# Will this change to a Trainium2 kernel pass its check?

The kernel runs 4 model parts in a row (aimv2, gmlpb, mamba370, rnnt) on the 8 cores of one Trainium2 chip. It is written with Tile and Bass and kept as a source tree under src/, which a build step joins into one file. The check builds it, runs it in the instruction-level simulator with the race detector on, and compares the outputs with a reference. The source before the change passes.

## The change

~~~diff
--- a/src/aimv2/dense.py
+++ b/src/aimv2/dense.py
@@ -1,4 +1,4 @@
-from src.aimv2.down import down_first
+from src.aimv2.down import first_out, first_sums
 from src.aimv2.gate_up import gate_up
 from src.aimv2.project import norm, project
 from src.common.dims import ACT, GELU, LN_EXP, SILU
@@ -35,7 +35,8 @@
         nc.scalar.preload_act_table_set(LN_EXP)
         copied[0].hold(nc.tensor, copied[1])
         k.dve.hold(nc.tensor, ready)
-        *_, ready = down_first(k, 0, k.bank[4])
+        first_sums(k, 0, k.bank[4])
+        ready = first_out(k, 0, k.bank[4])
         turn.tiles([k.bank[b] for b in (5, 7, 3, 6)])
         warm(k, k.bank[0], 4)
         ready = dense_in.norm_in(k, ready, [k.bank[4]])
--- a/src/aimv2/down.py
+++ b/src/aimv2/down.py
@@ -1,33 +1,29 @@
 from src.common.dims import ABC, ALU, D
 from src.common.section import finished
-def down_first(k, n, bank, between=1):
-    nc, pe, dve = k.nc, k.pe, k.dve
-    for f in range(22):
+TILES = 22
+def first_sums(k, n, bank, lo=0, hi=TILES, last_use=False):
+    nc = k.nc
+    for f in range(lo, hi):
         k.stream.ready(nc.tensor, f"down{n}{f // 8}")
-        last = nc.tensor.matmul(bank[0:ABC, :], k["hid"][:, f, 0:ABC], k[f"down{n}{f // 8}"][:, f % 8, :], start=f == 0, stop=f == 21)
-        if f == 21:
-            c = pe(last)
-            for j in range(3):
-                k.stream.release(f"down{n}{j}", pe, c, last=False)
-            pe.hold(nc.vector, c)
-            cols = slice(512 * n, 512 * n + 512)
-            c = dve(nc.vector.tensor_tensor(k["y0_0"][:, cols], bank[0:ABC, :], k["x1_0"][:, cols], ALU.add))
-            finished(k, "y0_0", (dve, c))
-        if f % between == between - 1:
-            yield c if f == 21 else None
-def down_rest(k, bank):
-    nc, pe, dve = k.nc, k.pe, k.dve
-    for f in range(22):
+        last = nc.tensor.matmul(bank[0:ABC, :], k["hid"][:, f, 0:ABC], k[f"down{n}{f // 8}"][:, f % 8, :], start=f == 0, stop=f == TILES - 1)
+    return k.pe(last)
+def first_out(k, n, bank):
+    k.pe.hold(k.nc.vector)
+    cols = slice(512 * n, 512 * n + 512)
+    c = k.dve(k.nc.vector.tensor_tensor(k["y0_0"][:, cols], bank[0:ABC, :], k["x1_0"][:, cols], ALU.add))
+    finished(k, "y0_0", (k.dve, c))
+    return c
+def rest_sums(k, bank):
+    nc = k.nc
+    for f in range(TILES):
         for n in range(2):
             k.stream.ready(nc.tensor, f"down{n}{f // 8}")
-            last = nc.tensor.matmul(bank[D * n:D * n + D, :], k["hid"][:, f, ABC:ABC + D], k[f"down{n}{f // 8}"][:, f % 8, :], start=f == 0, stop=f == 21)
-        if f == 21:
-            c = pe(last)
-            for n in range(2):
-                for j in range(3):
-                    k.stream.release(f"down{n}{j}", pe, c)
-            pe.hold(nc.vector, c)
-            finished(k, "y0_1", (dve, dve(nc.vector.tensor_tensor(k["y0_1"][:], bank[:], k["x1_1"][:], ALU.add))))
-        if f % 2:
-            yield
+            last = nc.tensor.matmul(bank[D * n:D * n + D, :], k["hid"][:, f, ABC:ABC + D], k[f"down{n}{f // 8}"][:, f % 8, :], start=f == 0, stop=f == TILES - 1)
+    c = k.pe(last)
+    for n in range(2):
+        for j in range(3):
+            k.stream.release(f"down{n}{j}", k.pe, c)
+def rest_out(k, bank):
+    k.pe.hold(k.nc.vector)
+    finished(k, "y0_1", (k.dve, k.dve(k.nc.vector.tensor_tensor(k["y0_1"][:], bank[:], k["x1_1"][:], ALU.add))))
 
--- a/src/gmlpb/dense_out.py
+++ b/src/gmlpb/dense_out.py
@@ -1,4 +1,4 @@
-from src.aimv2.down import down_first
+from src.aimv2.down import first_sums
 from src.common.dims import ABC, ALU
 from src.common.feed import warm
 from src.common.section import finished, section
@@ -28,6 +28,5 @@
         warm(k, k.bank[4], 8)
         finished(k, "send4", (dve, norm_in(k, c, k.bank[6])))
         tap_diagonals(k)
-        for _ in down_first(k, 1, k.bank[4], 22):
-            pass
+        first_sums(k, 1, k.bank[7], 10)
 
--- a/src/gmlpb/spatial.py
+++ b/src/gmlpb/spatial.py
@@ -1,5 +1,5 @@
+from src.aimv2.down import first_sums
 from src.common.dims import ABC
-from src.common.feed import warm
 from src.common.section import behind, finished, section
 from src.gmlpb.config import TILE
 def spatial(k):
@@ -26,5 +26,5 @@
         for b in range(4):
             finished(k, f"bank{b}", (pe, pe.n), copied[b])
         behind(k)
-        warm(k, k.bank[4], 10)
+        first_sums(k, 1, k.bank[7], 0, 10)
 
--- a/src/mamba370/mix.py
+++ b/src/mamba370/mix.py
@@ -8,6 +8,7 @@
         k, nc = self.k, self.k.nc
         bank = self.banks[h % 2]
         k.act.hold(nc.tensor, self.exp[h - 2][1] if h > 1 else self.rows)
+        k.dve.hold(nc.tensor, self.columns)
         c = k.pe(nc.tensor.matmul(bank[:], k["heads"][:, h:h + 1].to_broadcast([12, 128]), k["run3"][:], start=True, stop=True))
         self.scaled[h] = (bank, c)
     def fade(self, h):
--- a/src/mamba370/project.py
+++ b/src/mamba370/project.py
@@ -5,7 +5,7 @@
     nc, recv, hT = k.nc, k["recv4"], k["mhT"]
     k.pool(nc.gpsimd.memset(k["pre"][:, :, 0:4], 0.0))
     ready = []
-    for t, (engine, lane) in enumerate(((nc.vector, k.dve), (nc.scalar, k.act), (nc.vector, k.dve), (nc.gpsimd, k.pool))):
+    for t, (engine, lane) in enumerate(((nc.vector, k.dve), (nc.scalar, k.act), (nc.vector, k.dve), (nc.scalar, k.act))):
         copy = engine.copy if engine is nc.scalar else engine.tensor_copy
         ready.append((lane, lane(copy(hT[:, t, 0:480].rearrange("p (i c j) -> p i c j", i=STEPS, c=CORES), recv[:, :, t, 0:A].rearrange("p c (i j) -> p i c j", i=STEPS)))))
     ready.append((k.dve, k.dve(nc.vector.tensor_copy(hT[:, :, 480:512].rearrange("p k (c j) -> p k c j", c=CORES), recv[:, :, :, A:AB].rearrange("p c k j -> p k c j")))))
--- a/src/mamba370/sequence.py
+++ b/src/mamba370/sequence.py
@@ -1,10 +1,11 @@
-from src.aimv2.down import down_rest
-from src.common.feed import Feed, warm
+from src.aimv2.down import first_out, rest_sums
+from src.common.feed import warm
 from src.common.section import behind, finished, section
 from src.mamba370 import link
 from src.mamba370.mix import Mix
 from src.mamba370.project import Project, in_order
 from src.mamba370.steps import running_sum, softplus, step_sizes
+from src.rnnt.loads import biases
 EXP = "exp_and_others"
 def sequence(k):
     nc = k.nc
@@ -12,15 +13,19 @@
         p = Project(k, k.bank[1:3], k.bank[3:5])
         for lane, c in in_order(k):
             lane.hold(nc.tensor, c)
-        ready = step_sizes(k, k.bank[7])
+        ready = step_sizes(k, k.bank[6])
         k.pe.hold(nc.sync)
-        k.stream.issue("mwo10")
+        k.stream.issue("rback0")
         nc.scalar.preload_act_table_set(EXP)
         p.tile(2, nc.vector, k.dve)
         ready = softplus(k, ready)
+        k.dve.hold(nc.sync, first_out(k, 1, k.bank[7]))
+        rows = biases(k, k.io[0])
+        k.stream.issue("mwo10")
         p.tile(3, nc.scalar, k.act)
         p.tile(0, nc.vector, k.dve)
-        mix = Mix(k, k.bank[5:7], running_sum(k, ready, k.bank[7], k.bank[0]))
+        mix = Mix(k, [k.bank[5], k.bank[6]], running_sum(k, ready, k.bank[6], k.bank[0]))
+        k.pool.hold(nc.tensor)
         p.conv(2)
         p.tile(1, nc.scalar, k.act)
         mix.spread(0)
@@ -54,7 +59,8 @@
         mix.join(3)
         mix.product(3, vd)
         end = mix.finish(1, nc.vector, k.dve)
+        finished(k, ["rrow", "bo", "bmd"], (k.io[0], rows))
         finished(k, "send5", (k.dve, end), (k.pool, first))
         behind(k)
-        Feed(down_rest(k, k.bank[0])).drain()
+        rest_sums(k, k.bank[0])
 
--- a/src/rnnt/last.py
+++ b/src/rnnt/last.py
@@ -1,29 +1,27 @@
+from src.aimv2.down import rest_out
 from src.common.dims import LN_EXP, SIGMOID
 from src.common.feed import Feed, warm
 from src.common.section import behind, finished, section
 from src.mamba370 import own
 from src.rnnt.drive import drive
-from src.rnnt.loads import biases
 from src.rnnt.loop import loop
 from src.rnnt.mlp import mlp, residual, statistics
 def last(k):
     nc = k.nc
     with section(k, "last"):
-        rows = biases(k, k.io[2])
         padded = k.pool(nc.gpsimd.memset(k["trC"][:], 0.0))
         nc.scalar.preload_act_table_set(LN_EXP)
         gained, squared = own.gains_out(k)
+        rest_out(k, k.bank[0])
         k.dve.hold(nc.sync, gained[0])
         k.stream.issue("mwo11")
-        first = Feed(own.w_out(k, 0, gained, lambda: k.act.hold(nc.vector, scale), k.bank[0]))
+        first = Feed(own.w_out(k, 0, gained, lambda: k.act.hold(nc.vector, scale), k.bank[2]))
         first.take(4)
         scale = own.sums(k, squared, k.bank[1])
         nc.scalar.preload_act_table_set(SIGMOID)
         first.drain()
         ready = k.dve.n
-        k.io[2].hold(nc.tensor, rows)
         ready = drive(k, ready)
-        k.io[2].hold(nc.vector, rows)
         k.pool.hold(nc.vector, padded)
         k.stream.issue("rup0")
         k.stream.issue("rdn0")
--- a/src/rnnt/plan.py
+++ b/src/rnnt/plan.py
@@ -2,7 +2,7 @@
 from src.common.dims import A, BF16, F32, STEPS
 from src.rnnt.config import DIM, GATES
 PLAN = {
-    "rrow": (W + 16896, [1, GATES], BF16),
+    "rrow": (W, [1, GATES], BF16),
     "rxT": (W + 41760, [128, 4, A], BF16),
     "drive": (W + 42272, [A, 3, DIM], BF16),
     "trT": (W + 45344, [128, STEPS + 1, 128], BF16),
@@ -11,8 +11,8 @@
     "hb": (W + 49184, [128, 128], BF16),
     **{n: (W + 49440 + 512 * i, [128, 128], F32) for i, n in enumerate(("rg", "zg", "ng", "rn", "rn2", "zh", "omz", "nt"))},
     "trC": (W + 53536, [128, 4, 64], BF16),
-    "bo": (W + 19968, [128, 128], BF16),
-    "bmd": (W + 20224, [128, 128], BF16),
+    "bo": (W + 3072, [128, 128], BF16),
+    "bmd": (W + 3328, [128, 128], BF16),
     "x3": (W + 54048, [128, 2, 128], F32),
     "rhn": (W + 55072, [128, 2, 128], BF16),
     "rhT": (W + 55584, [128, 4, 64], BF16),
--- a/src/schedule.py
+++ b/src/schedule.py
@@ -37,8 +37,9 @@
     exchange.send(k, (k["recv4"][:], k["send4"][:], "R p q l -> S p R q l"))
     sequence(k)
     exchange.send(k, (k["recv5"][:], k["send5"][:], "R p S f l -> S p R f l"))
-    y1, first, rest = outputs.gather(k, ("y1_all", k["y1"][:]), ("y0_first", k["y0_0"][:]), ("y0_rest", k["y0_1"][:]))
+    y1, first = outputs.gather(k, ("y1_all", k["y1"][:]), ("y0_first", k["y0_0"][:]))
     last(k)
+    rest, = outputs.gather(k, ("y0_rest", k["y0_1"][:]))
     outputs.store(k, outs[1], y1, ABC)
     y2, = outputs.gather(k, ("y2_all", k["y2"][:]))
     outputs.store(k, outs[0], first, ABC)
~~~

## Review

The diff moves bank 7 to the down1 sums, reorders waits, and loads rrow, bo and bmd earlier. From the sequence.py hunk: which banks, lanes and stream tiles does the section use, and in what order, before and after the inserted lines?

~~~text
$ cat -n src/mamba370/sequence.py | sed -n '1,62p'
1	from src.aimv2.down import down_rest
2	from src.common.feed import Feed, warm
3	from src.common.section import behind, finished, section
4	from src.mamba370 import link
5	from src.mamba370.mix import Mix
6	from src.mamba370.project import Project, in_order
7	from src.mamba370.steps import running_sum, softplus, step_sizes
8	EXP = "exp_and_others"
9	def sequence(k):
10	    nc = k.nc
11	    with section(k, "mamba_sequence"):
12	        p = Project(k, k.bank[1:3], k.bank[3:5])
13	        for lane, c in in_order(k):
14	            lane.hold(nc.tensor, c)
15	        ready = step_sizes(k, k.bank[7])
16	        k.pe.hold(nc.sync)
17	        k.stream.issue("mwo10")
18	        nc.scalar.preload_act_table_set(EXP)
19	        p.tile(2, nc.vector, k.dve)
20	        ready = softplus(k, ready)
21	        p.tile(3, nc.scalar, k.act)
22	        p.tile(0, nc.vector, k.dve)
23	        mix = Mix(k, k.bank[5:7], running_sum(k, ready, k.bank[7], k.bank[0]))
24	        p.conv(2)
25	        p.tile(1, nc.scalar, k.act)
26	        mix.spread(0)
27	        p.conv(3)
28	        mix.fade(0)
29	        mix.spread(1)
30	        p.conv(0)
31	        got, copied = link.links(k, [(k.dve, p.u[3]), (k.act, mix.rows), *p.evac.values()], [k.bank[1], k.bank[2], k.bank[0]])
32	        p.conv(1)
33	        k.dve.hold(nc.tensor, mix.columns)
34	        p.gate(0, k.bank[7])
35	        mix.spread(2)
36	        mix.fade(1)
37	        mix.join(0)
38	        k.dve.hold(nc.tensor, got)
39	        k.act.hold(nc.tensor, copied)
40	        vd = link.values(k, p.u[1], k.bank[1])
41	        mix.acc = k.bank[3:5]
42	        mix.product(0, vd)
43	        mix.fade(2)
44	        mix.spread(3)
45	        mix.join(1)
46	        mix.product(1, vd)
47	        mix.fade(3)
48	        p.gate(1, k.bank[2])
49	        k.stream.release("wf", k.pe, k.pe.n)
50	        mix.join(2)
51	        first = mix.finish(0, nc.gpsimd, k.pool)
52	        mix.product(2, vd)
53	        warm(k, k.bank[0], 4)
54	        mix.join(3)
55	        mix.product(3, vd)
56	        end = mix.finish(1, nc.vector, k.dve)
57	        finished(k, "send5", (k.dve, end), (k.pool, first))
58	        behind(k)
59	        Feed(down_rest(k, k.bank[0])).drain()
~~~

Sequence.py lines 12 to 59 show bank 7 used by step_sizes, running_sum and p.gate(0), and lines 12 to 14 hold the tensor engine on in_order. Following the project.py hunk, the question is which lanes in_order returns and what Project's tile, conv and gate wait for, now that one hT copy moves from the pool lane to the act lane.

~~~text
$ cat -n src/mamba370/project.py | sed -n '1,80p'
1	from src.common.dims import A, AB, ACT, ALU, CORES, STEPS
2	from src.common.lanes import Ring
3	from src.mamba370.config import VAL, Z
4	def in_order(k):
5	    nc, recv, hT = k.nc, k["recv4"], k["mhT"]
6	    k.pool(nc.gpsimd.memset(k["pre"][:, :, 0:4], 0.0))
7	    ready = []
8	    for t, (engine, lane) in enumerate(((nc.vector, k.dve), (nc.scalar, k.act), (nc.vector, k.dve), (nc.gpsimd, k.pool))):
9	        copy = engine.copy if engine is nc.scalar else engine.tensor_copy
10	        ready.append((lane, lane(copy(hT[:, t, 0:480].rearrange("p (i c j) -> p i c j", i=STEPS, c=CORES), recv[:, :, t, 0:A].rearrange("p c (i j) -> p i c j", i=STEPS)))))
11	    ready.append((k.dve, k.dve(nc.vector.tensor_copy(hT[:, :, 480:512].rearrange("p k (c j) -> p k c j", c=CORES), recv[:, :, :, A:AB].rearrange("p c k j -> p k c j")))))
12	    return ready
13	class Project:
14	    def __init__(self, k, banks, conv_banks):
15	        self.k, self.ring, self.conv_ring, self.evac, self.turned = k, Ring(banks), Ring(conv_banks), {}, 0
16	        self.u, self.last = {}, {}
17	    def dense(self, bank, lo, m):
18	        k = self.k
19	        for kt in range(4):
20	            last = k.nc.tensor.matmul(bank[0:m, :], k["wf"][:, kt, lo:lo + m], k["mhT"][:, kt, :], start=kt == 0, stop=kt == 3)
21	        return k.pe(last)
22	    def tile(self, f, engine, lane):
23	        k, bank = self.k, self.ring.take(self.k.nc.tensor)
24	        c = self.dense(bank, VAL + 128 * f, 128)
25	        k.pe.hold(engine, c)
26	        copy = engine.copy if engine is k.nc.scalar else engine.tensor_copy
27	        n = lane(copy(k["pre"][:, f, 4:516], bank[:]))
28	        self.ring.give((lane, n))
29	        self.evac[f] = (lane, n)
30	    def conv(self, f):
31	        k, nc, bank = self.k, self.k.nc, self.conv_ring.take(self.k.nc.tensor)
32	        lane, n = self.evac[f]
33	        lane.hold(nc.tensor, n)
34	        for j in range(4):
35	            last = nc.tensor.matmul(bank[:], k["dtap"][:, 4 * f + j, :], k["pre"][:, f, 1 + j:513 + j], start=j == 0, stop=j == 3)
36	        self.u[f] = self.silu(k["u"][:, f, :], bank, k.pe(last))
37	        self.conv_ring.give((k.dve, self.u[f]))
38	    def gate(self, f, bank):
39	        c = self.dense(bank, Z + 128 * f, 128)
40	        return self.silu(self.k["zs"][:, f, :], bank, c)
41	    def silu(self, out, bank, ready):
42	        k, th = self.k, self.k[f"th{self.turned % 2}"]
43	        k.pe.hold(k.nc.scalar, ready)
44	        k.dve.hold(k.nc.scalar, self.last.get(self.turned % 2, 0))
45	        c = k.act(k.nc.scalar.activation(th[:], bank[:], ACT.Tanh))
46	        k.act.hold(k.nc.vector, c)
47	        self.last[self.turned % 2] = n = k.dve(k.nc.vector.scalar_tensor_tensor(out, th[:], 1.0, bank[:], ALU.add, ALU.mult))
48	        self.turned += 1
49	        return n
~~~

Project.py line 6 puts the pre memset on the pool lane, and conv, lines 30 to 35, reads pre without a wait of its own on the pool lane; the removed pool copy of hT used to carry that order to the tensor engine. Sequence's hunk adds k.pool.hold(nc.tensor). From the diff's Mix change: what do mix.columns, rows, spread and the constructor wait for?

~~~text
$ cat -n src/mamba370/mix.py | sed -n '1,75p'
1	from src.common.dims import A, AB, ACT, ALU, CORES, STEPS
2	from src.mamba370.config import BEHIND, HEAD
3	class Mix:
4	    def __init__(self, k, banks, sums):
5	        self.k, self.banks, (self.rows, self.columns) = k, banks, sums
6	        self.scaled, self.read, self.exp, self.joined = {}, {}, {}, {}
7	    def spread(self, h):
8	        k, nc = self.k, self.k.nc
9	        bank = self.banks[h % 2]
10	        k.act.hold(nc.tensor, self.exp[h - 2][1] if h > 1 else self.rows)
11	        c = k.pe(nc.tensor.matmul(bank[:], k["heads"][:, h:h + 1].to_broadcast([12, 128]), k["run3"][:], start=True, stop=True))
12	        self.scaled[h] = (bank, c)
13	    def fade(self, h):
14	        k, nc, rc, i = self.k, self.k.nc, self.k["runc"], h % 2
15	        bank, c = self.scaled[h]
16	        k.pe.hold(nc.vector, c)
17	        k.dve.hold(nc.vector, self.columns)
18	        k.dve.hold(nc.scalar, self.columns)
19	        if h:
20	            k.act.hold(nc.vector, self.exp[h - 1][0])
21	        for a in range(4):
22	            last = nc.vector.tensor_scalar(k["dg"][:, a, :], bank[:, 128 * a:128 * a + 128], rc[:, a, h:h + 1], 0.0, ALU.add, ALU.min)
23	        n = k.dve(last)
24	        k.pe.hold(nc.scalar, c)
25	        k.dve.hold(nc.scalar, max(n, self.joined.get(h - 2, 0)))
26	        diag = k.act(nc.scalar.activation(k[f"fdd{i}"][:], k["dg"][:], ACT.Exp))
27	        for a, (lo, cols) in enumerate(BEHIND):
28	            last = nc.scalar.activation(k[f"fdo{i}"][:, lo:lo + cols], bank[:, 128 * a + 128:512], ACT.Exp, bias=rc[:, a, h:h + 1])
29	        self.exp[h] = (diag, k.act(last))
30	    def join(self, h):
31	        k, nc, i = self.k, self.k.nc, h % 2
32	        k.act.hold(nc.vector, self.exp[h][1])
33	        if h > 1:
34	            k.pe.hold(nc.vector, self.read[h - 2])
35	        k.dve(nc.vector.tensor_tensor(k[f"ltd{i}"][:], k[f"fdd{i}"][:], k["gtd"][:], ALU.mult))
36	        self.joined[h] = k.dve(nc.vector.tensor_tensor(k[f"lto{i}"][:], k[f"fdo{i}"][:], k["gto"][:], ALU.mult))
37	    def product(self, h, ready):
38	        k, nc, i = self.k, self.k.nc, h % 2
39	        out = self.acc[h // 2][HEAD * i:HEAD * i + HEAD, :]
40	        k.dve.hold(nc.tensor, max(self.joined[h], ready))
41	        for a in range(4):
42	            last = nc.tensor.matmul(out[:, 128 * a:128 * a + 128], k["vd"][:, a, h, :], k[f"ltd{i}"][:, a, :], start=a == 0, stop=False, skip_group_check=True)
43	            if a < 3:
44	                lo, cols = BEHIND[a]
45	                last = nc.tensor.matmul(out[:, 128 * a + 128:512], k["vd"][:, a, h, :], k[f"lto{i}"][:, lo:lo + cols], start=False, stop=a == 2, skip_group_check=True)
46	        self.read[h] = k.pe(last)
47	    def finish(self, f, engine, lane):
48	        k, nc, mix, send, zs = self.k, self.k.nc, self.k["mix"], self.k["send5"], self.k["zs"]
49	        k.pe.hold(nc.vector, self.read[2 * f + 1])
50	        if f:
51	            k.pool.hold(nc.vector)
52	        c = k.dve(nc.vector.scalar_tensor_tensor(mix[:], k["u"][:, f, :], k["skip"][:, f:f + 1], self.acc[f][:], ALU.mult, ALU.add))
53	        k.dve.hold(engine, c)
54	        view = lambda t: t.rearrange("p (i c j) -> p c i j", i=STEPS, c=CORES)
55	        lane(engine.tensor_tensor(send[:, :, f, 0:A].rearrange("p c (i j) -> p c i j", i=STEPS), view(mix[:, 0:480]), view(zs[:, f, 0:480]), ALU.mult))
56	        view = lambda t: t.rearrange("p (c j) -> p c j", c=CORES)
57	        return lane(engine.tensor_tensor(send[:, :, f, A:AB], view(mix[:, 480:512]), view(zs[:, f, 480:512]), ALU.mult))
~~~

Sequence.py passes bank 6 instead of bank 7 to step_sizes and running_sum while Mix also gets bank 6. From that hunk: which engines write and read the bank handed to step_sizes and running_sum in src/mamba370/steps.py, and what orders the last of those reads before later tensor writes?

~~~text
$ cat -n src/mamba370/steps.py | sed -n '1,60p'
1	from src.common.dims import ACT, ALU, BF16
2	from src.mamba370.config import DT, T
3	def wide(t):
4	    return t.unsqueeze(1).to_broadcast([128, 4, 4])
5	def step_sizes(k, bank):
6	    nc, pe, act, dve = k.nc, k.pe, k.act, k.dve
7	    xb, ab = k["xb"], k["ab"]
8	    for r in range(4):
9	        for kt in range(4):
10	            last = nc.tensor.matmul(bank[:, 4 * r:4 * r + 4], k["mhT"][:, kt, 128 * r:128 * r + 128], k["wf"][:, kt, DT:DT + 4], start=kt == 0, stop=kt == 3)
11	    pe.hold(nc.vector, pe(last))
12	    c = dve(nc.vector.tensor_tensor(xb[:], bank[:, 0:16].rearrange("p (r h) -> p r h", r=4), wide(k["hdt"][:, 0, :]), ALU.add))
13	    dve.hold(nc.scalar, c)
14	    for func, extra in ((ACT.Abs, {}), (ACT.Exp, {"scale": -1.0}), (ACT.Ln, {"bias": 1.0})):
15	        act.hold(nc.scalar)
16	        c = act(nc.scalar.activation(ab[:], (xb if func is ACT.Abs else ab)[:], func, **extra))
17	    return c
18	def softplus(k, ready):
19	    nc, dve = k.nc, k.dve
20	    xb, ab, da, dt = k["xb"], k["ab"], k["da"], k["dtc"]
21	    k.act.hold(nc.vector, ready)
22	    dve(nc.vector.scalar_tensor_tensor(dt[:], xb[:], 0.0, ab[:], ALU.max, ALU.add))
23	    dve.hold(nc.vector)
24	    return dve(nc.vector.scalar_tensor_tensor(da[:], dt[:], -1.0, wide(k["hf"][:]), ALU.mult, ALU.mult))
25	def running_sum(k, ready, bank, row_bank):
26	    nc, pe, act, dve = k.nc, k.pe, k.act, k.dve
27	    da, runp, parts = k["da"][:].rearrange("p r h -> p (r h)"), k["runp"], k["parts"]
28	    dve.hold(nc.tensor, ready)
29	    nc.tensor.matmul(bank[:, 16:32], k["causalf"][:], da, start=True, stop=False, skip_group_check=True)
30	    for r in (3, 2, 1):
31	        last = nc.tensor.matmul(bank[:, 32 - 4 * r:32], k["onef"][:].to_broadcast([128, 128]), da[:, 0:4 * r], start=False, stop=r == 1, skip_group_check=True)
32	    pe.hold(nc.vector, pe(last))
33	    total = bank[:, 16:32].rearrange("p (r h) -> p r h", r=4)
34	    dve(nc.vector.tensor_copy(parts[:, :, 0:4], total))
35	    dve.hold(nc.vector)
36	    dve(nc.vector.tensor_tensor(runp[:], total, parts[:, :, 0:4], ALU.subtract))
37	    dve.hold(nc.vector)
38	    dve(nc.vector.tensor_copy(parts[:, :, 4:8], runp[:]))
39	    dve.hold(nc.vector)
40	    c = dve(nc.vector.tensor_tensor(parts[:, :, 8:12], runp[:], parts[:, :, 4:8], ALU.subtract))
41	    dve.hold(nc.tensor, c)
42	    rows = row_bank[:].bitcast(BF16)
43	    for r in range(4):
44	        last = nc.tensor.transpose(rows[0:12, 128 * r:128 * r + 128], parts[:, r, :], k["ident"][:])
45	    pe.hold(nc.scalar, pe(last))
46	    copied = act(nc.scalar.copy(k["run3"][:], rows[0:12, 0:T]))
47	    return copied, dve(nc.vector.tensor_scalar(k["runc"][:], total, -1.0, None, ALU.mult))
~~~

In steps.py line 47 the columns count is the last bank read of running_sum, and the new hold in spread waits for it before bank 6 is rewritten. From the down hunks, bank 7 now holds the down1 sums, begun in spatial and completed in dense_out, until sequence reads them, and bank 0 holds the rest sums from sequence to last. Which lines in src/gmlpb use banks in between?

~~~text
$ grep -rnE 'bank\[[0-9b:]|banks=|k\.bank\b|stream\.(issue|release)|def (issue|release|ready)' src/gmlpb
src/gmlpb/dense_in.py:69:        k.stream.release(f"win{j}", pe, pe.n)
src/gmlpb/dense_out.py:17:                k.stream.issue("mwo00")
src/gmlpb/dense_out.py:20:                last = nc.tensor.matmul(k.bank[5][0:ABC, :], prod[:, u, :], k[f"wout{h}"][:, u % 8, :], start=u == 0, stop=False)
src/gmlpb/dense_out.py:22:        c = pe(nc.tensor.matmul(k.bank[5][0:ABC, :], k["ones"][row, 0:ABC], k["brow"][row, 0:512], start=False, stop=True))
src/gmlpb/dense_out.py:24:            k.stream.release(f"wout{h}", pe, c)
src/gmlpb/dense_out.py:26:        c = dve(nc.vector.tensor_tensor(y[:], k.bank[5][0:ABC, :], k["y0_0"][:, 0:512], ALU.add))
src/gmlpb/dense_out.py:28:        warm(k, k.bank[4], 8)
src/gmlpb/dense_out.py:29:        finished(k, "send4", (dve, norm_in(k, c, k.bank[6])))
src/gmlpb/dense_out.py:31:        for _ in down_first(k, 1, k.bank[4], 22):
src/gmlpb/position.py:12:            k.stream.release(name, k.pool, c)
src/gmlpb/position.py:19:            ps, t = bank[:].bitcast(BF16)[0:ABC, 0:768].rearrange("p (c t) -> p c t", c=8), self.done
src/gmlpb/spatial.py:13:                ps = k.bank[2 * q + th]
src/gmlpb/spatial.py:20:                    k.stream.issue("down11")
src/gmlpb/spatial.py:29:        warm(k, k.bank[4], 10)
~~~

The diff also issues rback0 ahead of mwo10, lets rest_out read bank 0 from within last, and relocates rrow, bo and bmd near W. From those names: where are mwo10, wf and the stream's class declared, and which lines issue, release or read rback0, mwo10, wf, rrow, bo and bmd?

~~~text
$ grep -rnE 'rback|"mwo|"wf"|rrow|"bo"|"bmd"|class Stream|\bW = |W \+ ([0-9]{1,4}|1[0-9]{4}|20[0-9]{3}),|biases' src
src/aimv2/plan.py:8:    "wqkv": (W + 20480, [128, 8, 3, 128], BF16),
src/aimv2/plan.py:31:    "x1_1": (W + 4096, [128, 512], F32),
src/aimv2/plan.py:32:    "h2_0": (W + 6144, [ABC, DIM], BF16),
src/aimv2/plan.py:33:    "h2_1": (W + 8192, [128, 512], BF16),
src/aimv2/plan.py:34:    "h2T": (W + 9216, [128, 8, OWN], BF16),
src/aimv2/plan.py:35:    "y0_0": (W + 12352, [ABC, DIM], BF16),
src/aimv2/plan.py:36:    "y0_1": (W + 14400, [128, 512], BF16),
src/aimv2/plan.py:37:    "stats2": (W + 15424, [128, 16], F32),
src/common/stream.py:4:class Stream:
src/gmlpb/plan.py:5:WPP = [W + 12352, W + 13888, W + 16640, W + 18176, *(EXTRA + 1536 * i for i in range(4))]
src/gmlpb/plan.py:8:    "y1": (W + 15552, [ABC, DIM], BF16),
src/gmlpb/plan.py:9:    "wposT": (W + 20480, [ABC, CORES, T], BF16),
src/gmlpb/dense_out.py:17:                k.stream.issue("mwo00")
src/mamba370/project.py:20:            last = k.nc.tensor.matmul(bank[0:m, :], k["wf"][:, kt, lo:lo + m], k["mhT"][:, kt, :], start=kt == 0, stop=kt == 3)
src/mamba370/sequence.py:17:        k.stream.issue("mwo10")
src/mamba370/sequence.py:49:        k.stream.release("wf", k.pe, k.pe.n)
src/mamba370/plan.py:7:    "hn": (W + 16896, [AB, 512], BF16),
src/mamba370/plan.py:8:    "mjunk": (W + 17920, [AB, 512], BF16),
src/mamba370/plan.py:9:    "send4": (W + 18944, [128, 4, AB], BF16),
src/mamba370/plan.py:12:    "mhT": (W + 20448, [128, 4, T], BF16),
src/mamba370/plan.py:15:    "zs": (W + 9728, [128, 2, T], BF16),
src/mamba370/plan.py:28:    "fdo1": (W + 16896, [128, 768], BF16),
src/mamba370/plan.py:29:    "fdd1": (W + 18432, [128, 4, 128], BF16),
src/mamba370/plan.py:33:    "mix": (W + 6144, [128, T], F32),
src/mamba370/steps.py:10:            last = nc.tensor.matmul(bank[:, 4 * r:4 * r + 4], k["mhT"][:, kt, 128 * r:128 * r + 128], k["wf"][:, kt, DT:DT + 4], start=kt == 0, stop=kt == 3)
src/mamba370/own.py:34:            k.stream.ready(nc.tensor, f"mwo{n}{q // 8}")
src/mamba370/own.py:35:        last = nc.tensor.matmul(bank[0:AB, :], k["mg"][:, q, :], k[f"mwo{n}{q // 8}"][:, q % 8, :], start=q == 0, stop=q == 15)
src/mamba370/own.py:39:                k.stream.release(f"mwo{n}{h}", pe, c)
src/mamba370/weights.py:8:    nc, dve, wf, cols = k.nc, k.dve, k["wf"], column(k, "mamba370_g_a", 8)
src/mamba370/loads.py:11:W_IN = [("wzv", [128, 2, 8, 256], _zv), ("wpg", [128, 8, 260], _pg), ("wf", [128, 4, 772], None)]
src/mamba370/loads.py:12:W_OUT = [[(f"mwo{n}{h}", [128, 8, 512], _out(n, h)) for h in range(2)] for n in range(2)]
src/rnnt/drive.py:14:        c = pe(nc.tensor.matmul(ps[0:A, :], k["ones"][0:1, 0:A], k["rrow"][:, 512 * gate:512 * gate + 512], start=False, stop=True))
src/rnnt/last.py:6:from src.rnnt.loads import biases
src/rnnt/last.py:12:        rows = biases(k, k.io[2])
src/rnnt/last.py:17:        k.stream.issue("mwo11")
src/rnnt/loop.py:30:    k.stream.ready(nc.tensor, "rback0", "rback1")
src/rnnt/loop.py:39:                    w = k[f"rback{kt // 2}"][:, kt % 2, gate, 128 * g:128 * g + 128]
src/rnnt/loop.py:68:        k.stream.release(f"rback{h}", pe, pe.n)
src/rnnt/mlp.py:22:    dve(nc.vector.tensor_tensor(x3[:, h, :], k.bank[BANK[h]][:, 0:128], k["bo"][:], ALU.add))
src/rnnt/mlp.py:84:    dve(nc.vector.tensor_tensor(k["x3"][:], k["x3"][:], k["bmd"][:].unsqueeze(1).to_broadcast([128, 2, 128]), ALU.add))
(47 lines in all)
~~~

The greps gave src/common/stream.py as the home of Stream, bank 5, 6 and 4 as the banks named in dense_out, and mix at W+6144 as mamba's lowest listed tile; rrow's new W+0 owner stays unseen. From stream.issue("rback0") and the dropped release calls: how does Stream place tiles in slots, wait on releases, and treat issue order?

~~~text
$ cat -n src/common/stream.py | sed -n '1,60p'
1	from src.common.arena import RING, SLOT, SLOTS
2	from src.common.lanes import Lane
3	from src.common.section import finished
4	class Stream:
5	    def __init__(self, k, loads, slots):
6	        self.k, self.loads, self.next = k, loads, 0
7	        self.lane = [Lane(k.tc, f"slot{s}") for s in range(SLOTS)]
8	        self.slot = {load[0]: s for load, s in zip(loads, slots, strict=True)}
9	        self.holder, self.freed = {}, set()
10	        self.credit, self.arrival = {}, {}
11	        k.lanes += self.lane
12	        k.loose |= set(self.lane)
13	    def restart(self):
14	        self.credit, self.arrival = {}, {}
15	    def take(self, engine):
16	        name, shape, _ = self.loads[self.next]
17	        s = self.slot[name]
18	        old = self.holder.get(s)
19	        assert old is None or old in self.freed, f"{name} would overwrite {old}, which is still in use"
20	        for lane, count in self.credit.pop(s, ()):
21	            lane.hold(engine, count)
22	        self.holder[s] = name
23	        self.next += 1
24	        return self.k.place(name, RING + SLOT * s, shape)
25	    def issue(self, upto):
26	        k = self.k
27	        while upto not in self.holder.values() or self.holder[self.slot[upto]] != upto:
28	            name, _, parts = self.loads[self.next]
29	            t, lane = self.take(k.nc.sync), self.lane[self.slot[name]]
30	            for where, src in parts(k):
31	                lane.dma(k.nc.sync.dma_start(out=t[where], in_=src))
32	            self.arrival[name] = lane.n
33	            finished(k, name, (lane, lane.n))
34	    def ready(self, engine, *names):
35	        for name in names:
36	            if name in self.arrival:
37	                self.lane[self.slot[name]].hold(engine, self.arrival[name])
38	    def release(self, name, lane, count, last=True):
39	        s = self.slot[name]
40	        arrived = [(self.lane[s], self.arrival[name])] if name in self.arrival else []
41	        finished(self.k, name, *arrived, (lane, count))
42	        if last:
43	            self.credit[s] = ((lane, count),)
44	            self.freed.add(name)
~~~

The earlier grep was cut at 40 of 47 lines, so rnnt's plan stayed hidden; a tile placed at W itself did not match its pattern, which asks for W + n. From the plan hunk: which tiles in the plans lie in W to W+6144 or overlap y0_0 and y0_1, and which lines give the stream slots?

~~~text
$ grep -rnE '\(W, |\(W \+ (1?[0-9]{1,4}), \[|SLOT|ROOM|slots|Stream\(|"down[0-9]|"rback|f"down|f"rback' src
src/main.py:25:    k.stream = Stream(k, schedule.LOADS, schedule.SLOT)
src/aimv2/down.py:6:        k.stream.ready(nc.tensor, f"down{n}{f // 8}")
src/aimv2/down.py:7:        last = nc.tensor.matmul(bank[0:ABC, :], k["hid"][:, f, 0:ABC], k[f"down{n}{f // 8}"][:, f % 8, :], start=f == 0, stop=f == 21)
src/aimv2/down.py:11:                k.stream.release(f"down{n}{j}", pe, c, last=False)
src/aimv2/down.py:22:            k.stream.ready(nc.tensor, f"down{n}{f // 8}")
src/aimv2/down.py:23:            last = nc.tensor.matmul(bank[D * n:D * n + D, :], k["hid"][:, f, ABC:ABC + D], k[f"down{n}{f // 8}"][:, f % 8, :], start=f == 0, stop=f == 21)
src/aimv2/down.py:28:                    k.stream.release(f"down{n}{j}", pe, c)
src/aimv2/plan.py:7:    "hT": (W, [128, 8, T], BF16),
src/aimv2/plan.py:30:    "x1_0": (W, [ABC, DIM], F32),
src/aimv2/plan.py:31:    "x1_1": (W + 4096, [128, 512], F32),
src/aimv2/plan.py:32:    "h2_0": (W + 6144, [ABC, DIM], BF16),
src/aimv2/plan.py:33:    "h2_1": (W + 8192, [128, 512], BF16),
src/aimv2/plan.py:34:    "h2T": (W + 9216, [128, 8, OWN], BF16),
src/aimv2/plan.py:35:    "y0_0": (W + 12352, [ABC, DIM], BF16),
src/aimv2/plan.py:36:    "y0_1": (W + 14400, [128, 512], BF16),
src/aimv2/plan.py:37:    "stats2": (W + 15424, [128, 16], F32),
src/aimv2/dense.py:11:ISSUE = {1: "down01", 2: "win1", 3: "win0", 5: "wout1"}
src/aimv2/loads.py:14:DOWN = [[(f"down{n}{j}", [128, 8, 512], _down(n, j, cnt)) for j, cnt in enumerate((8, 8, 6))] for n in range(2)]
src/schedule.py:16:SLOT = [*range(14), 1,
src/common/arena.py:9:SLOT = 8 * KB
src/common/arena.py:10:SLOTS = 14
src/common/arena.py:11:EXTRA = RING + SLOT * SLOTS
src/common/stream.py:1:from src.common.arena import RING, SLOT, SLOTS
src/common/stream.py:5:    def __init__(self, k, loads, slots):
src/common/stream.py:7:        self.lane = [Lane(k.tc, f"slot{s}") for s in range(SLOTS)]
src/common/stream.py:8:        self.slot = {load[0]: s for load, s in zip(loads, slots, strict=True)}
src/common/stream.py:24:        return self.k.place(name, RING + SLOT * s, shape)
src/gmlpb/plan.py:8:    "y1": (W + 15552, [ABC, DIM], BF16),
src/gmlpb/spatial.py:20:                    k.stream.issue("down11")
src/mamba370/plan.py:7:    "hn": (W + 16896, [AB, 512], BF16),
src/mamba370/plan.py:8:    "mjunk": (W + 17920, [AB, 512], BF16),
src/mamba370/plan.py:9:    "send4": (W + 18944, [128, 4, AB], BF16),
src/mamba370/plan.py:15:    "zs": (W + 9728, [128, 2, T], BF16),
src/mamba370/plan.py:28:    "fdo1": (W + 16896, [128, 768], BF16),
src/mamba370/plan.py:29:    "fdd1": (W + 18432, [128, 4, 128], BF16),
src/mamba370/plan.py:33:    "mix": (W + 6144, [128, T], F32),
src/rnnt/loop.py:30:    k.stream.ready(nc.tensor, "rback0", "rback1")
src/rnnt/loop.py:39:                    w = k[f"rback{kt // 2}"][:, kt % 2, gate, 128 * g:128 * g + 128]
src/rnnt/loop.py:68:        k.stream.release(f"rback{h}", pe, pe.n)
src/rnnt/plan.py:5:    "rrow": (W + 16896, [1, GATES], BF16),
(42 lines in all)
~~~

Stream.take asserts that the slot's earlier holder was released with last=True, and issue loads every entry up to its name in LOADS order; x1_0 starts at W and x1_1 at W+4096, so rrow, bo and bmd land on x1_0. From src/schedule.py line 16: where do rback0, mwo10 and the down tiles stand in LOADS and SLOT, and in what order do gathers run?

~~~text
$ cat -n src/schedule.py | sed -n '1,54p'
1	from src.aimv2 import loads as aimv2_loads
2	from src.aimv2.attention import attention
3	from src.aimv2.dense import dense
4	from src.common import exchange, outputs, vectors
5	from src.common.dims import AB, ABC
6	from src.common.section import section
7	from src.gmlpb import loads as gmlpb_loads
8	from src.gmlpb.dense_out import dense_out
9	from src.gmlpb.spatial import spatial
10	from src.mamba370 import loads as mamba_loads
11	from src.mamba370.sequence import sequence
12	from src.rnnt.last import last
13	from src.rnnt import loads as rnnt_loads
14	LOADS = [*gmlpb_loads.POSITION, *aimv2_loads.FIRST, *mamba_loads.W_IN, *aimv2_loads.DOWN[0], *gmlpb_loads.W_IN, *gmlpb_loads.W_OUT,
15	         *aimv2_loads.DOWN[1], *mamba_loads.W_OUT[0], *rnnt_loads.GATES, *mamba_loads.W_OUT[1], *rnnt_loads.DENSE]
16	SLOT = [*range(14), 1,
17	        0, 2, 3,
18	        4, 5, 6,
19	        7, 8, 9, 10, 11,
20	        12, 13, 1,
21	        0, 2,
22	        7, 8, 9, 10,
23	        11, 3,
24	        7, 8, 0, 2, 11]
25	def run(k):
26	    outs = k.outs
27	    attention(k)
28	    turn = "R e S t -> S e R t"
29	    exchange.send(k, (k["recv1a"][:], k["send1a"][:], turn), (k["recv1b"][:], k["send1b"][:], turn))
30	    with section(k, "vectors"):
31	        vectors.turn(k, k.bank[4:6])
32	    dense(k)
33	    exchange.send(k, (k["recv2"][:], k["gvn"][:].rearrange("p (s f) -> p s f", s=8), "R t S f -> S t R f"))
34	    spatial(k)
35	    exchange.send(k, (k["recv3"][:], k["send3"][:], "R f S q t -> S f R q t"))
36	    dense_out(k)
37	    exchange.send(k, (k["recv4"][:], k["send4"][:], "R p q l -> S p R q l"))
38	    sequence(k)
39	    exchange.send(k, (k["recv5"][:], k["send5"][:], "R p S f l -> S p R f l"))
40	    y1, first, rest = outputs.gather(k, ("y1_all", k["y1"][:]), ("y0_first", k["y0_0"][:]), ("y0_rest", k["y0_1"][:]))
41	    last(k)
42	    outputs.store(k, outs[1], y1, ABC)
43	    y2, = outputs.gather(k, ("y2_all", k["y2"][:]))
44	    outputs.store(k, outs[0], first, ABC)
45	    outputs.store_last(k, outs[0], rest)
46	    outputs.store(k, outs[2], y2, AB)
47	    outputs.store_halves(k, outs[3], outputs.gather_halves(k, k["y3"]))
~~~

The stream credits a slot on a release with last=True; the dropped release for the first sums had last=False and gave no credit, while rest_sums still releases the down tiles at its pe count c. From the imports of section and finished in sequence.py: how does the kernel hand over memory between owners, and treat finished, behind and section ends?

~~~text
$ cat -n src/common/section.py | sed -n '1,75p'
1	from contextlib import contextmanager
2	@contextmanager
3	def section(k, name):
4	    for lane in k.lanes:
5	        lane.restart()
6	    k.stream.restart()
7	    k.used, k.early, done = {}, {}, {}
8	    with k.tc.tile_critical(name=name, done=done):
9	        yield
10	        ends = [(lane, lane.n) for lane in k.lanes if lane.n and lane not in k.loose]
11	        for tensor_name, tensor in k.used.items():
12	            for lane, count in k.early.get(tensor_name, ends):
13	                done.setdefault((lane.sem, count), []).append(tensor[:])
14	        for lane in k.lanes:
15	            if lane.n:
16	                done.setdefault((lane.sem, lane.n), [])
17	    k.used = None
18	def finished(k, names, *at):
19	    for n in [names] if isinstance(names, str) else names:
20	        k.early[n] = at
21	def behind(k):
22	    t = k["scrap"]
23	    k.dve(k.nc.vector.memset(t[0:1, 0:1], 0.0))
24	    k.act(k.nc.scalar.copy(t[32:33, 0:1], k["eps"][32:33, :]))
25	    if k.pool.n:
26	        k.pool.hold(k.nc.gpsimd)
27	        k.pool(k.nc.gpsimd.memset(t[64:65, 0:1], 0.0))
~~~

Section.py shows tiles handed over between sections by per-tile end counts, and schedule.py puts the rnnt GATES loads before mwo10. Open hazards: x1_0 read by first_out in sequence, x1_1 read by rest_out in last, and rrow placed on x1_0. From mamba370's plan.py in the grep: which of its tiles lie within W to W+6144, or over y0_1 at W+14400?

~~~text
$ cat -n src/mamba370/plan.py | sed -n '1,60p'
1	from src.common.arena import EXTRA, RECV
2	from src.common.arena import WORK as W
3	from src.common.dims import AB, BF16, CORES, F32
4	from src.mamba370.config import DIM, T
5	PLAN = {
6	    "dtap": (W + 41728, [128, 16, 128], BF16),
7	    "hn": (W + 16896, [AB, 512], BF16),
8	    "mjunk": (W + 17920, [AB, 512], BF16),
9	    "send4": (W + 18944, [128, 4, AB], BF16),
10	    "mstats": (W + 64896, [128, 8], F32),
11	    "recv4": (RECV + 8704, [128, CORES, 4, AB], BF16),
12	    "mhT": (W + 20448, [128, 4, T], BF16),
13	    "pre": (W + 24544, [128, 4, 516], BF16),
14	    "u": (W + 28672, [128, 4, T], BF16),
15	    "zs": (W + 9728, [128, 2, T], BF16),
16	    **{n: (EXTRA + 64 * i, [128, 4, 4], F32) for i, n in enumerate(("xb", "ab", "da", "runp"))},
17	    "parts": (EXTRA + 256, [128, 4, 12], BF16),
18	    "run3": (W + 47872, [12, T], BF16),
19	    "th0": (W + 49920, [128, T], BF16),
20	    "th1": (W + 50944, [128, T], BF16),
21	    "runc": (W + 51968, [128, 4, 4], F32),
22	    "dtc": (W + 52032, [128, 4, 4], F32),
23	    "vd": (W + 52096, [128, 4, 4, 64], BF16),
24	    "gtd": (W + 54144, [128, 4, 128], BF16),
25	    "gto": (W + 55168, [128, 768], BF16),
26	    "fdd0": (W + 56704, [128, 4, 128], BF16),
27	    "fdo0": (W + 57728, [128, 768], BF16),
28	    "fdo1": (W + 16896, [128, 768], BF16),
29	    "fdd1": (W + 18432, [128, 4, 128], BF16),
30	    "dg": (W + 59264, [128, 4, 128], F32),
31	    **{f"ltd{i}": (W + 61312 + 1024 * i, [128, 4, 128], BF16) for i in range(2)},
32	    **{f"lto{i}": (W + (63360 if i == 0 else 8192), [128, 768], BF16) for i in range(2)},
33	    "mix": (W + 6144, [128, T], F32),
34	    "send5": (EXTRA + 6144, [128, CORES, 2, AB], BF16),
35	    "recv5": (RECV + 12800, [128, CORES, 2, AB], BF16),
36	    "mg": (W + 24576, [128, 16, AB], BF16),
37	    "sq": (W + 26624, [128, 16, AB], BF16),
38	    "y2": (W + 22528, [AB, DIM], BF16),
39	}
~~~

Mamba370's plan shows no tile within W to W+6144 and none over y0_1, so x1_0 and x1_1 survive there. Two points from the diff stay open: the queue behind biases(k, k.io[0]), since the added hold on first_out's count is on the sync engine, and bank 0 in last. Which lines give the io lanes and k.place?

~~~text
$ grep -rnE 'def biases|dma_start|\bio\[|\bio =|\.io\b|def place|BANK =|BANKS|bank\[0\]|def hold|def drive|ps = |"rback|f"rback\{?[a-z]?\}?", \[|\.hold\(nc\.tensor, ready\)|rows\[' src
src/aimv2/norm.py:14:        k.io[i].hold(nc.scalar)
src/aimv2/norm.py:24:        k.io[i].hold(nc.vector)
src/aimv2/project.py:52:    view, c = flip(k, k.bank[0], h1[:], 128, 4)
src/aimv2/dense.py:18:        rows = constants(k, k.io[0])
src/aimv2/dense.py:37:        k.dve.hold(nc.tensor, ready)
src/aimv2/dense.py:40:        warm(k, k.bank[0], 4)
src/aimv2/dense.py:45:        k.io[0].hold(nc.tensor, rows)
src/aimv2/dense.py:46:        k.io[0].hold(nc.vector, rows)
src/aimv2/attention.py:22:        ga, w, own_lane, vector_lane = k.io[TILES], k.io[TILES + 1:TILES + 4], k.io[TILES + 4], k.io[TILES + 5]
src/aimv2/attention.py:26:                ga.dma(nc.sync.dma_start(out=k["garows"][:], in_=k.ins["aimv2_g_a"].rearrange("(k p) -> k p", p=128)))
src/aimv2/attention.py:30:        k.pool.hold(nc.tensor, ready)
src/aimv2/loads.py:16:    k.io[i].dma(k.nc.sync.dma_start(out=k[f"xt{i}"][:], in_=k.ins["aimv2_x"][128 * i:128 * i + 128, :]))
src/aimv2/loads.py:18:    lane.dma(k.nc.sync.dma_start(out=k["wqkv"][:, :, i, :], in_=k.ins[f"aimv2_w_{'qkv'[i]}"].rearrange("(k p) n -> p k n", p=128)))
src/aimv2/loads.py:23:    lane.dma(nc.gpsimd.dma_start(out=abc[0:A, :], in_=x[0:480, :].rearrange("(i r) f -> i r f", i=10)[:, bass.ds(pid * 6, 6), :]))
src/aimv2/loads.py:25:        lane.dma(nc.gpsimd.dma_start(out=out, in_=x[lo:hi, :][bass.ds(pid * n, n), :]))
src/aimv2/loads.py:27:        lane.dma(nc.gpsimd.dma_start(out=d[D * n:D * n + D, :], in_=x[768:1280, 512 * n:512 * n + 512][bass.ds(pid * D, D), :]))
src/aimv2/loads.py:28:        lane.dma(nc.gpsimd.dma_start(out=k["gm_1"][D * n:D * n + D, :], in_=g[512 * n:512 * n + 512].partition_broadcast(D)))
src/aimv2/loads.py:29:    lane.dma(nc.gpsimd.dma_start(out=k["gm_0"][:], in_=g.partition_broadcast(ABC)))
src/aimv2/attend.py:49:    def place(self, b):
src/aimv2/attend.py:53:        ps = bank[:].bitcast(BF16)
src/aimv2/gate_up.py:13:    dve.hold(nc.tensor, ready)
src/common/kit.py:23:        self.io = [Lane(tc, f"io{i}") for i in range(16)]
src/common/kit.py:24:        self.lanes = [*self.engine_lanes, *self.io]
src/common/kit.py:25:        self.loose = set(self.io)
src/common/kit.py:26:    def place(self, name, offset, shape, dtype=BF16):
src/common/outputs.py:10:    start = k.nc.sync.dma_start
src/common/outputs.py:24:            k.nc.sync.dma_start(out=rows, in_=g[:, 0:30, :].rearrange("c (i j) f -> c i (j f)", j=SEQ))
src/common/outputs.py:28:            k.nc.sync.dma_start(out=out[768:1280, 512 * n:512 * n + 512].rearrange("(c r) f -> c r f", c=8), in_=g[:, D * n:D * n + D, :])
src/common/arena.py:18:    def place(self, name, offset, shape, dtype=BF16):
src/common/stream.py:31:                lane.dma(k.nc.sync.dma_start(out=t[where], in_=src))
src/common/lanes.py:12:    def hold(self, engine, count=None):
src/common/vectors.py:22:    start, pid = nc.gpsimd.dma_start, nc.gpsimd.partition_id()
src/common/vectors.py:26:            lane.dma(start(out=rows[lo:lo + src.shape[0], :], in_=src))
src/common/vectors.py:29:        lane.dma(start(out=rows[lo + 4 * f:lo + 4 * f + 4, :], in_=taps[:, bass.ds(pid * 256 + 128 * f, 128)]))
src/common/vectors.py:30:        lane.dma(start(out=rows[lo + 8 + 4 * f:lo + 12 + 4 * f, :], in_=taps[:, 2048 + 128 * f:2176 + 128 * f]))
src/common/flips.py:4:    ps = bank[:].bitcast(BF16).rearrange("p (t n) -> p t n", n=step)
src/gmlpb/dense_in.py:23:    k.dve.hold(nc.tensor, ready)
src/gmlpb/dense_in.py:26:        ps = banks[j]
src/gmlpb/dense_in.py:58:        ps = banks[g]
src/gmlpb/loads.py:22:    row, start = k["brow"], nc.sync.dma_start
(73 lines in all)
~~~

The last grep printed 40 of 73 lines and did not show the queue behind biases or the rnnt banks; of place and hold it printed the def lines, not the bodies. These stay open. Project.py lines 6 and 30 to 35, with the new pool hold, close the hazard on pre. Does the check on the changed kernel show a failure at an open point?

## Verdict

1. The change splits the down sums across sections, moves rrow, bo and bmd onto x1_0, and issues rback0 first.
2. pre: project.py line 6 zeroes columns 0:4 on pool; conv (lines 30-35) has no wait of its own on the pool lane. The removed pool hT copy ordered that memset through sequence.py line 14. The new pool hold stands before conv(2), the first conv, so this closes.
3. Bank 6: steps.py line 47 reads it last and returns columns; the new spread hold waits for that. Bank 7: the columns count comes after first_out on dve, and spread's new hold waits for it before gate(0).
4. Stream: first_sums drops its release, but rest_sums releases with a later pe count. GATES precede mwo10 in LOADS, so issue order holds.
5. x1_0 and x1_1: mamba370/plan.py puts nothing in W to W+6144. first_out reads x1_0, and the sync engine waits for it before biases. That covers rrow if biases loads on sync, which is likely but unseen, as is how place treats the overlay inside one section: both open.
6. Bank 0: rest_out reads it in last, and w_out moves to bank 2. drive receives dve's count taken after rest_out, likely its guard; most of its body is unseen, so open. A zero pe count is likely harmless, since project.py line 44 can hold on 0.
7. The heaviest risk is the queue behind biases; the explicit sync hold makes it likely safe. The kernel likely passes.

Forecast: passes.

## The check

~~~text
tile_stack_aimv2_gmlpb_mamba370_rnnt.py: 51 modules, 1928 lines
Relative error of output 0 in the simulator: 3.386e-03
Relative error of output 1 in the simulator: 5.303e-03
Relative error of output 2 in the simulator: 7.127e-03
Relative error of output 3 in the simulator: 8.396e-03
1 passed
~~~

## What the pass rests on

The kernel passed with output errors of at most 8.396e-03, so no failure showed at the open points. Two waits in the sequence.py hunk compete: the pool hold for pre and the sync hold before biases. From the import of biases in that hunk: which queue does biases in src/rnnt/loads.py use to load rrow, bo and bmd?

~~~text
$ cat -n src/rnnt/loads.py | sed -n '1,50p'
1	ALL = slice(None)
2	def _gates(name, h, order):
3	    def parts(k):
4	        src = k.ins[name][256 * h:256 * h + 256, :].rearrange("(k p) (g n) -> p k g n", p=128, g=3)
5	        out = []
6	        for kt in range(2):
7	            for to, fro, n in order:
8	                out.append(((ALL, kt, slice(to, to + n)), src[:, kt, fro:fro + n]))
9	        return out
10	    return parts
11	def _plain(name, lo, n, k0, k1):
12	    return lambda k: [(ALL, k.ins[name][k0:k1, lo:lo + n].rearrange("(k p) n -> p k n", p=128))]
13	GATES = [(f"rin{h}", [128, 2, 3, 512], _gates("rnnt_w_in", h, [(0, 0, 3)])) for h in range(2)]
14	GATES += [(f"rback{h}", [128, 2, 3, 512], _gates("rnnt_w_back", h, [(0, 2, 1), (1, 0, 2)])) for h in range(2)]
15	DENSE = [("rwo", [128, 4, 512], _plain("rnnt_w_o", 0, 512, 0, 512))]
16	DENSE += [(f"rup{h}", [128, 4, 1024], _plain("rnnt_w_mup", 1024 * h, 1024, 0, 512)) for h in range(2)]
17	DENSE += [(f"rdn{h}", [128, 8, 512], _plain("rnnt_w_mdown", 0, 512, 1024 * h, 1024 * h + 1024)) for h in range(2)]
18	def biases(k, lane):
19	    start = k.nc.sync.dma_start
20	    lane.dma(start(out=k["rrow"][:], in_=k.ins["rnnt_b_in"].unsqueeze(0)))
21	    for t, name in (("bo", "rnnt_b_o"), ("bmd", "rnnt_b_mdown")):
22	        for j in range(4):
23	            lane.dma(start(out=k[t][32 * j:32 * j + 32, :], in_=k.ins[name][128 * j:128 * j + 128].partition_broadcast(32)))
24	    return lane.n
~~~

Whether hold on a lane without a count waits for the lane's present total was left unread, and the pool hold in sequence.py is written so. The earlier grep named hold at src/common/lanes.py line 12. What do hold, restart and the lane call in that file do, so that the reach of the pool hold can be told?

~~~text
$ cat -n src/common/lanes.py | sed -n '1,50p'
1	class Lane:
2	    def __init__(self, tc, name):
3	        self.sem, self.n, self.seen = tc.alloc_semaphore(name), 0, {}
4	    def restart(self):
5	        self.n, self.seen = 0, {}
6	    def __call__(self, inst, by=1):
7	        inst.then_inc(self.sem, by)
8	        self.n += by
9	        return self.n
10	    def dma(self, inst):
11	        return self(inst, 16)
12	    def hold(self, engine, count=None):
13	        count = self.n if count is None else count
14	        if count > self.seen.get(engine.engine, 0):
15	            engine.wait_ge(self.sem, count)
16	            self.seen[engine.engine] = count
17	class Ring:
18	    def __init__(self, items):
19	        self.items, self.turn = list(items), -1
20	        self.credit = [None] * len(self.items)
21	    def take(self, *engines):
22	        self.turn += 1
23	        credit = self.credit[self.turn % len(self.items)]
24	        for lane, count in credit or ():
25	            for engine in engines:
26	                lane.hold(engine, count)
27	        return self.items[self.turn % len(self.items)]
28	    def give(self, *credit):
29	        self.credit[self.turn % len(self.items)] = credit
~~~

Project.py line 6 leaves the pre memset on the pool lane, and the pool hold is the candidate wait. From that line: which lines in src/mamba370 hold an engine on the pool lane, issue a gpsimd instruction, or touch pre, so that any other path from the memset to the tensor engine before conv(2) shows?

~~~text
$ grep -rnE 'pool|gpsimd|"pre"' src/mamba370
src/mamba370/mix.py:52:            k.pool.hold(nc.vector)
src/mamba370/project.py:6:    k.pool(nc.gpsimd.memset(k["pre"][:, :, 0:4], 0.0))
src/mamba370/project.py:27:        n = lane(copy(k["pre"][:, f, 4:516], bank[:]))
src/mamba370/project.py:35:            last = nc.tensor.matmul(bank[:], k["dtap"][:, 4 * f + j, :], k["pre"][:, f, 1 + j:513 + j], start=j == 0, stop=j == 3)
src/mamba370/sequence.py:28:        k.pool.hold(nc.tensor)
src/mamba370/sequence.py:56:        first = mix.finish(0, nc.gpsimd, k.pool)
src/mamba370/sequence.py:63:        finished(k, "send5", (k.dve, end), (k.pool, first))
src/mamba370/plan.py:13:    "pre": (W + 24544, [128, 4, 516], BF16),
~~~

biases does load on sync (src/rnnt/loads.py line 19), and hold without a count waits for the lane's present total (lanes.py line 13). The grep over src/mamba370 lists sequence.py line 28 as the one pool hold on the tensor engine there. Without that line, does conv's read of pre still have an order after the memset?

The pool hold on the tensor engine guards columns 0:4 of pre, zeroed by gpsimd at project.py line 6. conv at line 35 reads columns 1 + j to 513 + j, so with j from 0 it includes zeroed columns. Conv's wait at line 33 covers the evacuation copy into columns 4:516, and the hT copy that formerly carried the pool count now increments act. Without the hold, no wait in src/mamba370 puts those reads after the memset, so the race detector should report gpsimd's write against the tensor engine's read of pre.

~~~diff
--- a/src/mamba370/sequence.py
+++ b/src/mamba370/sequence.py
@@ -25,7 +25,6 @@
         p.tile(3, nc.scalar, k.act)
         p.tile(0, nc.vector, k.dve)
         mix = Mix(k, [k.bank[5], k.bank[6]], running_sum(k, ready, k.bank[6], k.bank[0]))
-        k.pool.hold(nc.tensor)
         p.conv(2)
         p.tile(1, nc.scalar, k.act)
         mix.spread(0)
~~~

Data race: the kernel likely builds, and the race detector should then stop the run with RaceCondition on pre, between the gpsimd memset of columns 0:4 and the first conv matmul on the tensor engine.

~~~text
tile_stack_aimv2_gmlpb_mamba370_rnnt.py: 51 modules, 1927 lines
E   concourse.bass_interp.WorkerRaceCondition: Worker process crashed during simulation: 1 (exit code 1), 2 (exit code 1), 3 (exit code 1), 4 (exit code 1), 5 (exit code 1), 6 (exit code 1), 7 (exit code 1), 8 (exit code 1)
E   Worker 1 raised bass_rust.RaceCondition: Single-core race (core 0)
E   READ(timed_kernel/pre_2338) without proper synchronization with prior op WRITE(timed_kernel/pre_2338) which is Pool instruction #100, but this READ is only synchronized with Pool instructions through #99.
E   Prior Instruction I-2339 :  PL Memset wait:S[pe]>=145 out=[dt.bfloat16@timed_kernel/pre_2338_set:[[2064, 128], [516, 4], [1, 4]]] mode=Const constant=0  update:S[pool]++1 layer=timed_kernel
E   Current Instruction I-2463 :  PE Matmult out=[dt.float32@bank3_set:[[512, 128], [1, 512]]] in=[dt.bfloat16@timed_kernel/pre_2338_set+1033:[[2064, 128], [1, 512]], dt.bfloat16@timed_kernel/dtap_2292_set+1024:[[2048, 128], [1, 128]]] start_tensor_calc=True stop_tensor_calc=False tile_size=(128, 128) tile_position=(0, 0)  layer=timed_kernel
E   Prior WRITE AP: PhysicalAccessPattern(ap=[[2064, 128], [516, 4], [1, 4]], offset=0, dtype=dt.bfloat16, dynamic_ap_info=None, memref='timed_kernel/pre_2338', memsetref='timed_kernel/pre_2338_set', shape_register=None, bass_ap=None)
E   Current READ AP: PhysicalAccessPattern(ap=[[2064, 128], [1, 512]], offset=1033, dtype=dt.bfloat16, dynamic_ap_info=None, memref='timed_kernel/pre_2338', memsetref='timed_kernel/pre_2338_set', shape_register=None, bass_ap=None)
E   Shadow view of prior WRITE:1665
E   Shadow view of current READ:1750
E   Prior Instruction Traceback:
E     File "test_sim_stack_aimv2_gmlpb_mamba370_rnnt.py", line 1161, in test_tile_stack_aimv2_gmlpb_mamba370_rnnt
E       _rtest()
E     File "test_sim_stack_aimv2_gmlpb_mamba370_rnnt.py", line 867, in test_tile_stack_aimv2_gmlpb_mamba370_rnnt
E       _ret = tile_stack_aimv2_gmlpb_mamba370_rnnt_kernel(tc, ins, outs)
E     File "src/main.py:26, in tile_stack_aimv2_gmlpb_mamba370_rnnt_kernel
E       schedule__run(k)
E     File "src/schedule.py:38, in schedule__run
E       mamba370_sequence__sequence(k)
E     File "src/mamba370/sequence.py:14, in mamba370_sequence__sequence
E       for lane, c in mamba370_project__in_order(k):
E     File "src/mamba370/project.py:6, in mamba370_project__in_order
E       k.pool(nc.gpsimd.memset(k["pre"][:, :, 0:4], 0.0))
E   Current Instruction Traceback:
E     File "test_sim_stack_aimv2_gmlpb_mamba370_rnnt.py", line 1161, in test_tile_stack_aimv2_gmlpb_mamba370_rnnt
E       _rtest()
E     File "test_sim_stack_aimv2_gmlpb_mamba370_rnnt.py", line 867, in test_tile_stack_aimv2_gmlpb_mamba370_rnnt
E       _ret = tile_stack_aimv2_gmlpb_mamba370_rnnt_kernel(tc, ins, outs)
E     File "src/main.py:26, in tile_stack_aimv2_gmlpb_mamba370_rnnt_kernel
E       schedule__run(k)
E     File "src/schedule.py:38, in schedule__run
E       mamba370_sequence__sequence(k)
E     File "src/mamba370/sequence.py:28, in mamba370_sequence__sequence
E       p.conv(2)
E     File "src/mamba370/project.py:35, in conv
E       last = nc.tensor.matmul(bank[:], k["dtap"][:, 4 * f + j, :], k["pre"][:, f, 1 + j:513 + j], start=j == 0, stop=j == 3)
E   caused by RuntimeError: in instruction I-2463: OpDebugInfo(OpDebugInfoData { op_name: None, tensorizer_id: None, filename: Some("tile_stack_aimv2_gmlpb_mamba370_rnnt.py"), lineno: Some(1375), bass_funcname: Some("mamba370_project__Project.conv"), kernel_name: Some("test_tile_stack_aimv2_gmlpb_mamba370_rnnt:timed_kernel"), 
E   (The other workers' errors are in this exception's `raised`, and on stderr.)
1 failed
~~~

## Why

In src/mamba370/project.py, line 6 has gpsimd zero columns 0:4 of pre and increments the pool semaphore. The first conv matmul, for f=2 and j=0, reads pre from column 1, while conv's wait at line 33 covers the evacuation copy into columns 4:516. Before the change, the hT copy on pool, issued after the memset, carried this order to the tensor engine through the counts in_order returns; the change moves that copy to act and adds k.pool.hold(nc.tensor) before conv(2). The changed kernel passed; with that line alone removed, worker 1 raised RaceCondition between the memset and that matmul. The runs do not isolate the bank moves or the sync hold before biases.

Here conv's read of pre held where the tensor engine first waited for a pool count covering the memset, and raced where that wait was gone.

Read before the verdict: src/mamba370/sequence.py:1-62, src/mamba370/project.py:1-80, src/mamba370/mix.py:1-75, src/mamba370/steps.py:1-60, src/common/stream.py:1-60, src/schedule.py:1-54, src/common/section.py:1-75, src/mamba370/plan.py:1-60.
